# Will this change to a Trainium2 kernel pass its check?

The kernel runs 3 model parts in a row (dcn, ernie, nllbd) on the 8 cores of one Trainium2 chip. It is written with Tile and Bass and kept as a source tree under src/, which a build step joins into one file. The check builds it, runs it in the instruction-level simulator with the race detector on, and compares the outputs with a reference. The source before the change passes.

## The change

~~~diff
--- a/src/common/exchange.py
+++ b/src/common/exchange.py
@@ -5,6 +5,7 @@
 from src.common.dims import CORES, GROUPS
 POOL = mybir.EngineType.Pool
 FIXED, RATE = 3.0, 0.15e6
+AHEAD = 2.0
 ALL_ENGINES = 16
 def address(arm, rank: int):
     logical = arm.logical - arm.logical % CORES + rank
@@ -19,40 +20,43 @@
         self.kit, self.cc, self.landings = kit, cc, landings
         self.sem = dict(zip(landings, cc.sems, strict=True))
         self.arrival: dict[str, float] = {}
-        self.rings_free, self.window_end = 0.0, 0.0
+        self.rings_free = 0.0
+        self.quiet, self.next_send = 0.0, 0.0
         self.deferred: list = []
-    def window(self, microseconds: float, behind) -> None:
+    def fence(self, behind) -> None:
         kit = self.kit
         fence = kit.nc.gpsimd.memset(kit.sb("fence")[:], 0.0)
         sync = mybir.DependencyInfo(mybir.DependencyClass.Sync, mybir.DependencyReason.DATA)
         kit.tc.add_manual_dep(fence.ins, behind.ins.name, sync, reason="sends behind a landed exchange")
-        self.window_end = kit.clock.now + microseconds
-        self._send_deferred()
-    def _fits(self, name: str) -> bool:
-        start = max(self.kit.clock.now, self.rings_free)
-        return self.kit.long_done or start + self.landings[name].nbytes() / RATE < self.window_end
-    def _send_deferred(self) -> None:
-        while self.deferred and self._fits(self.deferred[0][0]):
+    def send_deferred(self) -> None:
+        kit, now = self.kit, self.kit.clock.now
+        while self.deferred and (kit.long_done or self.quiet <= now < self.next_send - AHEAD):
             name, src, form = self.deferred.pop(0)
-            self._broadcast(name, src, False, **form)
-    def _broadcast(self, name: str, src, fill: bool, **form) -> None:
-        if fill:
-            self.deferred.append((name, src, form))
-            self._send_deferred()
-            return
+            self._send(name, src, form)
+    def _send(self, name: str, src, form: dict) -> None:
         out, sem = self.landings[name], self.sem[name]
         inc = self.cc.remote_dma_broadcast_einops(out, src, remote_sem=sem, **form)
         self.cc.wait_inc(sem, inc, acquire=[out])
         start = max(self.kit.clock.now, self.rings_free)
         self.rings_free = start + out.nbytes() / RATE
         self.arrival[name] = self.rings_free + FIXED
+    def _broadcast(self, name: str, src, fill: bool, **form) -> None:
+        if fill:
+            self.deferred.append((name, src, form))
+            self.send_deferred()
+            return
+        self._send(name, src, form)
+        if name in self.kit.expected:
+            self.arrival[name] = self.kit.clock.now + self.kit.expected[name]
+        self.quiet = self.arrival[name]
+        self.next_send = self.quiet + self.kit.windows.get(name, 0.0)
     def gather(self, name: str, src, pattern: str, sizes=None, fill: bool = False) -> None:
         self._broadcast(name, src, fill, repeat=pattern, sizes=sizes)
     def scatter(self, name: str, src, pattern: str, sizes=None, fill: bool = False) -> None:
         self._broadcast(name, src, fill, rearrange=pattern, sizes=sizes)
     def landed(self, name: str, share: float = 0.0):
         while name not in self.arrival:
-            self._send_deferred()
+            self.send_deferred()
             assert name in self.arrival or not self.kit.long_done, f"{name} is never sent"
             if name not in self.arrival:
                 yield 0.0, 1.0, 0.0
--- a/src/common/kit.py
+++ b/src/common/kit.py
@@ -17,6 +17,7 @@
         self.stream, self.pipeline = Stream(self, loads), Pipeline(self)
         self.sb, self.ring = self.arena.sb, self.arena.ring
         self.windows: dict[str, float] = {}
+        self.expected: dict[str, float] = {}
         self.hooks: dict[str, list] = {}
         self.landed: list = []
         self.log: list[tuple[str, float]] = []
@@ -38,12 +39,13 @@
         return self.arena.slots[slot].born in self.entered
     def event(self, name: str, inst=None) -> None:
         self.stream.event(name, inst)
-        if name in self.windows:
+        if name in self.hooks:
             self.landed.append((name, inst))
-    def open_windows(self) -> None:
+    def call_hooks(self) -> None:
         while self.landed:
             name, inst = self.landed.pop(0)
-            self.net.window(self.windows[name], inst)
-            for send in self.hooks.get(name, []):
+            self.net.fence(inst)
+            for send in self.hooks[name]:
                 send()
+        self.net.send_deferred()
 
--- a/src/common/weave.py
+++ b/src/common/weave.py
@@ -6,14 +6,15 @@
 REST = 1.0
 LEAST = 1.8
 class Fill:
-    def __init__(self, clock: Clock, chain):
-        self.clock, self.chain, self.light, self.ready = clock, chain, False, 0.0
+    def __init__(self, clock: Clock, chain, after_unit):
+        self.clock, self.chain, self.after_unit, self.light, self.ready = clock, chain, after_unit, False, 0.0
         self.in_light = False
     def spend(self, budget: float, end: float, only_light: bool) -> None:
         self.in_light = only_light
         while budget > 0.0 and self.ready < max(end, self.clock.now + 0.1) and not (only_light and not self.light):
             self.clock.now = max(self.clock.now, self.ready)
             unit = next(self.chain, None)
+            self.after_unit()
             if unit is None:
                 return
             busy, gap, *network = unit
--- a/src/ernie/enter.py
+++ b/src/ernie/enter.py
@@ -20,9 +20,9 @@
         cols = slice(part * SHARE, (part + 1) * SHARE)
         over = rstd[:, cols].unsqueeze(1).broadcast_to([P, KD, SHARE])
         nc.vector.tensor_tensor(out=kit.sb(f"ernie.hT.{'abc'[part]}")[:], in0=yT[:, :, cols], in1=over, op=ALU.mult)
-        if part < 2:
+        if part == 0:
             gather(kit, part)
 def gather(kit, part: int) -> None:
     name = "abc"[part]
-    kit.net.gather(f"ernie.hT.all.{name}", kit.sb(f"ernie.hT.{name}")[:], "R p k t -> S p R k t", fill=part == 1)
+    kit.net.gather(f"ernie.hT.all.{name}", kit.sb(f"ernie.hT.{name}")[:], "R p k t -> S p R k t", fill=part > 0)
 
--- a/src/nllbd/plan.py
+++ b/src/nllbd/plan.py
@@ -13,9 +13,9 @@
     narrow = {"wq": "qkv", "wk": "qkv", "wv": "qkv", "wcq": "cq", "wck": "ckv", "wcv": "ckv"}
     return [Slot(f"nllbd.{n}", (P, KD, P), BF16, "ernie.o.a" if last != "ckv" else "dcn.c2", f"nllbd.{last}") for n, last in narrow.items()] + [
         Slot("nllbd.wo", (P, KD, D), BF16, "ernie.up.a", "nllbd.o"),
-        Slot("nllbd.wco", (P, KD, D), BF16, "nllbd.o", "nllbd.co"),
+        Slot("nllbd.wco", (P, KD, D), BF16, "nllbd.attn", "nllbd.co"),
         Slot("nllbd.wup", (P, KD, HIDDEN), BF16, "nllbd.in", "nllbd.up"),
-        Slot("nllbd.wd", (P, CORES, KH, P), BF16, "nllbd.o", "nllbd.down"),
+        Slot("nllbd.wd", (P, CORES, KH, P), BF16, "nllbd.in", "nllbd.down"),
         Slot("nllbd.mem", (P, MEM_BLOCKS, D), BF16, "dcn.c2", "nllbd.mem"),
         Slot("nllbd.memT", (P, KD, MEMORY), BF16, "nllbd.mem", "nllbd.ckv"),
         Slot("nllbd.ckT", (P, MEMORY), BF16, "nllbd.ckv", "nllbd.cattn"),
--- a/src/plan.py
+++ b/src/plan.py
@@ -32,11 +32,12 @@
     return [
         *d["c0"], *d["cols"],
         *held("dcn.x", d["d1"][:1]), *d["d1"][1:], *d["d2"][:1], *d["c1"], *d["d2"][1:], *d["d3"], *d["rows"][:1], *d["c2"], *d["rows"][1:],
-        *e["cols"], *e["rope"], *n["vectors"][:1], *n["vectors"][2:], *e["heads"], *n["memory"], *e["out"][:1],
-        *held("ernie.hT.a", e["out"][1:], e["up"]),
-        *held("ernie.mix.a", n["vectors"][1:2], e["down"], n["narrow"]),
-        *held("ernie.h2T.a", n["own"]),
-        *held("nllbd.in", n["mlp"][:1]),
-        *held("nllbd.mix.own", n["cross"], n["mlp"][1:]),
+        *e["cols"], *e["rope"], *n["vectors"][:1], *n["vectors"][2:], *e["heads"], *n["memory"], *e["out"][:2],
+        *held("ernie.hT.a", e["out"][2:]),
+        *held("ernie.mix.a", n["vectors"][1:2], e["up"], e["down"]),
+        *held("ernie.h2T.a", n["narrow"]),
+        *held("ernie.part.a", n["own"]),
+        *held("nllbd.in", n["cross"], n["mlp"][:1]),
+        *held("nllbd.mix.own", n["mlp"][1:]),
     ]
 
--- a/src/schedule.py
+++ b/src/schedule.py
@@ -16,9 +16,9 @@
 from src.nllbd import leave as nllbd_leave
 from src.nllbd import mlp as nllbd_mlp
 OUTPUTS = {"out0": (4, SHARE), "out1.a": (1, SHARE // 2), "out1.e": (1, SHARE // 2), "out1.b": (1, SHARE), "out1.c": (1, SHARE)}
-WINDOWS = {
-    "ernie.hT.a": 8.0, "ernie.mix.a": 7.0, "ernie.h2T.a": 6.5, "ernie.part.a": 3.5, "nllbd.in": 14.0,
-    "nllbd.mix.own": 15.0, "nllbd.mix.cross": 14.0,
+EXPECTED = {
+    "ernie.hT.all.a": (9.0, 10.0), "ernie.mix.in.a": (4.5, 7.5), "ernie.h2T.all.a": (5.0, 7.0), "ernie.part.in.a": (5.0, 3.5),
+    "nllbd.in": (4.0, 14.0), "nllbd.mix.own": (4.0, 18.0), "nllbd.mix.cross": (4.0, 14.0), "nllbd.hid.all": (9.0, 3.0),
 }
 def run(tc, ins, outs) -> None:
     with tc.sbuf_pool(name="sbuf", bufs=1) as sbuf, tc.psum_pool(name="psum", bufs=1) as psum, tc.manual_schedule():
@@ -28,9 +28,9 @@
         landings |= {name: outputs.landing(kit, name, *sizes) for name, sizes in OUTPUTS.items()}
         with exchange.opened(kit, landings) as kit.net:
             dcn(kit)
-            kit.fill = Fill(kit.clock, filling_chain(kit))
-            kit.windows = dict(WINDOWS)
-            weave(kit.clock, long_chain(kit), kit.fill, lambda us: warm(kit, us), kit.open_windows, kit.end_long)
+            kit.fill = Fill(kit.clock, filling_chain(kit), kit.net.send_deferred)
+            kit.expected, kit.windows = ({name: times[i] for name, times in EXPECTED.items()} for i in range(2))
+            weave(kit.clock, long_chain(kit), kit.fill, lambda us: warm(kit, us), kit.call_hooks, kit.end_long)
             kit.enter("end.fill")
             kit.outputs["out1.c"].send()
             kit.outputs["out1.c"].own()
@@ -82,6 +82,7 @@
     kit.outputs = make_outputs(kit)
     y0, y1a = kit.outputs["out0"], kit.outputs["out1.a"]
     kit.hooks = {
+        "ernie.hT.a": [lambda: ernie_enter.gather(kit, 1)],
         "ernie.mix.a": [lambda: ernie_enter.gather(kit, 2)],
         "ernie.h2T.a": [lambda: y0.send(1)],
         "nllbd.in": [lambda: y0.send(1)],
~~~

## Review

The diff reworks when deferred sends go out (src/common/exchange.py), adds EXPECTED times, moves weight loads in src/plan.py and changes hooks in src/schedule.py. Starting from the hunks in src/schedule.py: which chains, hooks and sends does this file set up, and in which order do they stand?

~~~text
$ cat -n src/schedule.py | sed -n '15,94p'
15	from src.nllbd import enter as nllbd_enter
16	from src.nllbd import leave as nllbd_leave
17	from src.nllbd import mlp as nllbd_mlp
18	OUTPUTS = {"out0": (4, SHARE), "out1.a": (1, SHARE // 2), "out1.e": (1, SHARE // 2), "out1.b": (1, SHARE), "out1.c": (1, SHARE)}
19	WINDOWS = {
20	    "ernie.hT.a": 8.0, "ernie.mix.a": 7.0, "ernie.h2T.a": 6.5, "ernie.part.a": 3.5, "nllbd.in": 14.0,
21	    "nllbd.mix.own": 15.0, "nllbd.mix.cross": 14.0,
22	}
23	def run(tc, ins, outs) -> None:
24	    with tc.sbuf_pool(name="sbuf", bufs=1) as sbuf, tc.psum_pool(name="psum", bufs=1) as psum, tc.manual_schedule():
25	        kit = Kit(tc, ins, outs, sbuf, psum, plan.STAGES, plan.slots(), plan.loads())
26	        kit.vec = Vectors(kit, plan.GROUPS)
27	        landings = {name: kit.sb(name)[:] for name in plan.LANDINGS}
28	        landings |= {name: outputs.landing(kit, name, *sizes) for name, sizes in OUTPUTS.items()}
29	        with exchange.opened(kit, landings) as kit.net:
30	            dcn(kit)
31	            kit.fill = Fill(kit.clock, filling_chain(kit))
32	            kit.windows = dict(WINDOWS)
33	            weave(kit.clock, long_chain(kit), kit.fill, lambda us: warm(kit, us), kit.open_windows, kit.end_long)
34	            kit.enter("end.fill")
35	            kit.outputs["out1.c"].send()
36	            kit.outputs["out1.c"].own()
37	            nllbd_leave.finish(kit)
38	            kit.outputs["out1.c"].finish(fence=True)
39	        kit.enter("end")
40	        print("LOG", kit.clock.now, [(n, round(t, 1)) for n, t in kit.log])
41	def make_outputs(kit) -> dict:
42	    y0, ya, yb, yc = (kit.sb(name) for name in ("dcn.y", "ernie.y.a", "ernie.y.b", "ernie.y.c"))
43	    half, out = SHARE // 2, lambda name, *args, **more: outputs.Output(kit, name, *args, **more)
44	    every = [
45	        out("out0", y0[:], 0, 0, blocks=4, pieces=4),
46	        out("out1.a", ya[:], 1, 0, part=(1, 2)),
47	        out("out1.e", yb[:half, :], 1, 0, part=(0, 2)),
48	        out("out1.b", yb[half:, :], 1, 1),
49	        out("out1.c", yc[:], 1, 2),
50	    ]
51	    return {o.name: o for o in every}
52	def dcn(kit) -> None:
53	    consts.make(kit)
54	    dcn_enter.load(kit)
55	    kit.enter("dcn.in")
56	    warm(kit, 5.0)
57	    turns = kit.ring(2, 4)
58	    dcn_enter.turned(kit, turns, 0)
59	    kit.enter("dcn.c0")
60	    tiles = cross.start(kit, kit.ring(0, 2))
61	    dcn_enter.turned(kit, turns, 1)
62	    dcn_enter.own_channels(kit)
63	    kit.vec.turn("dcn.cols", kit.ring(6, 1))
64	    cross.run(kit, 0, tiles)
65	    kit.enter("dcn.d1")
66	    deep.first(kit, kit.ring(2, 4))
67	    kit.enter("dcn.d2")
68	    sums = deep.start_second(kit, kit.ring(2, 2))
69	    kit.enter("dcn.c1")
70	    cross.run(kit, 1, pairs.banks(kit.ring(0, 2), 4))
71	    deep.second(kit, sums)
72	    kit.enter("dcn.d3")
73	    sums = deep.last(kit, kit.ring(4, 4))
74	    kit.enter("dcn.c2")
75	    tail.cross(kit, kit.ring(0, 4))
76	    tail.norm(kit)
77	    rope.double(kit)
78	    warm(kit, 3.0)
79	    tail.finish(kit, sums)
80	def long_chain(kit):
81	    high, landed = kit.ring(6, 2), kit.net.landed
82	    kit.outputs = make_outputs(kit)
83	    y0, y1a = kit.outputs["out0"], kit.outputs["out1.a"]
84	    kit.hooks = {
85	        "ernie.mix.a": [lambda: ernie_enter.gather(kit, 2)],
86	        "ernie.h2T.a": [lambda: y0.send(1)],
87	        "nllbd.in": [lambda: y0.send(1)],
88	        "nllbd.mix.own": [lambda: y0.send(2), lambda: y1a.send(1)],
89	    }
90	    def stage(name: str, chain):
91	        kit.enter(name)
92	        yield from chain
93	    yield from stage("ernie.norm", ernie_enter.run(kit, kit.ring(0, 4)))
94	    kit.vec.turn("ernie.cols", kit.ring(6, 1))
~~~

Lines 84 to 89 of src/schedule.py hold the hooks and lines 30 to 33 the weave, but the lines shown stop at 94, inside long_chain. Reading on from there: which stages does the long chain run, and which units stand in filling_chain?

~~~text
$ cat -n src/schedule.py | sed -n '93,170p'
93	    yield from stage("ernie.norm", ernie_enter.run(kit, kit.ring(0, 4)))
94	    kit.vec.turn("ernie.cols", kit.ring(6, 1))
95	    for name in ("wk", "wq", "wv"):
96	        scale_rows(kit, kit.sb(f"ernie.{name}"), range(8), "ernie_g_a", kit.nc.scalar.mul)
97	    rope.tables(kit, kit.ring(2, 2))
98	    kit.vec.turn("nllbd.turned", kit.ring(7, 1))
99	    yield 2.0, 0.0
100	    yield from stage("nllbd.mem", memory.turned(kit, kit.ring(0, 4)))
101	    yield from landed("ernie.hT.all.a")
102	    yield from stage("ernie.qkv.a", qkv.run(kit, kit.ring(4, 4), QUERIES["a"]))
103	    yield from stage("ernie.attn.a", attention.attend(kit, "a", (0,), kit.ring(4, 2), kit.ring(6, 1), kit.ring(7, 1)))
104	    attention.send(kit, A)
105	    yield from landed("ernie.mix.in.a", 5.5)
106	    to_scale = [(kit.sb(f"ernie.{name}"), k) for name in ("wg", "wu") for k in range(8)]
107	    def scale_some(count: int = 4) -> None:
108	        for _ in range(min(count, len(to_scale))):
109	            weight, k = to_scale.pop(0)
110	            scale_rows(kit, weight, [k], "ernie_g_m", kit.nc.vector.tensor_scalar_mul)
111	    yield from stage("ernie.o.a", oproj.run(kit, high, A, beside=scale_some))
112	    scale_some(16)
113	    yield from landed("ernie.h2T.all.a", 6.0)
114	    kit.vec.turn("nllbd.norms", high)
115	    yield from stage("ernie.up.a", mlp.up(kit, high, A))
116	    yield from stage("ernie.down.a", mlp.down(kit, high, A))
117	    y0.own()
118	    yield from landed("ernie.part.in.a", 8.0)
119	    yield from stage("ernie.out.a", ernie_leave.run(kit, high, A))
120	    yield from stage("nllbd.in", nllbd_enter.run(kit))
121	    yield from landed("nllbd.in", 6.0)
122	    yield 0.0, 1.5
123	    yield from narrow.norm(kit, high, kit.sb("nllbd.in"), "a", parts=2)
124	    yield from stage("nllbd.qkv", narrow.qkv(kit, high))
125	    yield from stage("nllbd.attn", attend.own(kit, high))
126	    yield from landed("nllbd.mix.own", 7.0)
127	    yield from stage("nllbd.o", residual.run(kit, high, "o", kit.sb("nllbd.in")))
128	    yield from stage("nllbd.cq", narrow.norm(kit, high, kit.sb("nllbd.x"), "c"))
129	    yield from narrow.cross_q(kit, high)
130	    yield from stage("nllbd.cattn", attend.cross(kit, high))
131	    yield from landed("nllbd.mix.cross", 6.0)
132	    yield from stage("nllbd.co", residual.run(kit, high, "co", kit.sb("nllbd.x")))
133	    yield from stage("nllbd.up", narrow.norm(kit, high, kit.sb("nllbd.x"), "m"))
134	    yield from nllbd_mlp.up(kit, high)
135	    y0.finish()
136	    y1a.own()
137	    y1a.finish()
138	    yield from landed("nllbd.hid.all", 10.0)
139	    yield from stage("nllbd.down", nllbd_mlp.down(kit, high))
140	    yield from stage("nllbd.out", nllbd_leave.send(kit))
141	def filling_chain(kit):
142	    low, most, landed = kit.ring(0, 4), kit.ring(0, 5), kit.net.landed
143	    def stage(name: str, chain, light: bool = False):
144	        kit.fill.light = light
145	        yield 0.0, 0.0
146	        kit.enter(name)
147	        yield from chain
148	    low_attention = kit.ring(0, 4), kit.ring(4, 1), kit.ring(5, 1)
149	    yield from stage("ernie.qkv.e", qkv.run(kit, low, QUERIES["e"]))
150	    yield from stage("ernie.attn.e", attention.attend(kit, "e", (1,), *low_attention))
151	    yield from landed("ernie.hT.all.b")
152	    yield from stage("ernie.qkv.b", qkv.run(kit, low, QUERIES["b"]))
153	    yield from stage("ernie.attn.b", attention.attend(kit, "b", (2, 3), *low_attention))
154	    attention.send(kit, B)
155	    yield from stage("nllbd.ckv", memory.products(kit, low), light=True)
156	    yield from landed("ernie.hT.all.c")
157	    yield from stage("ernie.qkv.c", qkv.run(kit, low, QUERIES["c"]))
158	    yield from landed("ernie.mix.in.b")
159	    yield from stage("ernie.o.b", oproj.run(kit, most, B), light=True)
160	    yield from stage("ernie.attn.c", attention.attend(kit, "c", (4, 5), *low_attention))
161	    attention.send(kit, C)
162	    yield from landed("ernie.h2T.all.b")
163	    yield from stage("ernie.up.b", mlp.up(kit, most, B), light=True)
164	    yield from stage("ernie.down.b", mlp.down(kit, most, B), light=True)
165	    yield from landed("ernie.mix.in.c")
166	    yield from stage("ernie.o.c", oproj.run(kit, most, C), light=True)
167	    yield from landed("ernie.part.in.b")
168	    yield from stage("ernie.out.b", ernie_leave.run(kit, most, B))
169	    for name in ("out1.e", "out1.b"):
170	        kit.outputs[name].send()
~~~

Lines 93 to 140 of src/schedule.py give the long chain's order, and 149 to 170 the fill units as far as the listing goes. The src/plan.py hunk moves the ernie up and nllbd narrow loads behind later events, and the cross load from nllbd.mix.own to the earlier nllbd.in. How does src/plan.py define held, STAGES, the slots and the load order before the change?

~~~text
$ cat -n src/plan.py | sed -n '1,60p'
1	from dataclasses import replace
2	from src.common import consts
3	from src.common.arena import Stage
4	from src.dcn import plan as dcn
5	from src.ernie import plan as ernie
6	from src.nllbd import plan as nllbd
7	LONG = [
8	    ("dcn.in", 0, 8), ("dcn.c0", 8, 13), ("dcn.d1", 12, 22), ("dcn.d2", 21, 36), ("dcn.c1", 25, 36),
9	    ("dcn.d3", 35, 40), ("dcn.c2", 39, 52), ("ernie.norm", 51, 58), ("nllbd.mem", 55, 63), ("ernie.qkv.a", 60, 67),
10	    ("ernie.attn.a", 64, 75), ("ernie.o.a", 72, 84), ("ernie.up.a", 81, 90), ("ernie.down.a", 87, 98),
11	    ("ernie.out.a", 95, 101), ("nllbd.in", 98, 112), ("nllbd.qkv", 109, 114), ("nllbd.attn", 111, 125),
12	    ("nllbd.o", 122, 131), ("nllbd.cq", 128, 137), ("nllbd.cattn", 134, 147), ("nllbd.co", 144, 153),
13	    ("nllbd.up", 150, 166), ("nllbd.down", 163, 172), ("nllbd.out", 168, 175), ("end", 170, 175),
14	]
15	FILL = [
16	    ("ernie.qkv.e", 70, 76), ("ernie.attn.e", 73, 82), ("ernie.qkv.b", 79, 88), ("ernie.attn.b", 85, 100),
17	    ("nllbd.ckv", 97, 104), ("ernie.qkv.c", 101, 110), ("ernie.o.b", 107, 118), ("ernie.attn.c", 115, 128),
18	    ("ernie.up.b", 125, 140), ("ernie.down.b", 137, 147), ("ernie.o.c", 144, 154), ("ernie.out.b", 151, 158),
19	    ("ernie.up.c", 155, 165), ("ernie.down.c", 162, 170), ("ernie.out.c", 167, 175), ("end.fill", 170, 175),
20	]
21	STAGES = [Stage(*s) for s in LONG] + [Stage(*s, fills=True) for s in FILL]
22	FIRST, LAST = "dcn.in", "end"
23	GROUPS = [*dcn.GROUPS, *ernie.GROUPS, *nllbd.GROUPS]
24	LANDING = "dcn.in"
25	LANDINGS = [s.name for s in (*dcn.landings(LANDING), *ernie.landings(LANDING), *nllbd.landings(LANDING))]
26	def slots():
27	    shared = [*consts.slots(FIRST, LAST, "ernie.qkv.c", "ernie.norm"), *(slot for group in GROUPS for slot in group.slots())]
28	    return shared + dcn.slots() + dcn.landings(LANDING) + ernie.slots() + ernie.landings(LANDING) + nllbd.slots() + nllbd.landings(LANDING)
29	def loads():
30	    d, e, n = dcn.loads(), ernie.loads(), nllbd.loads()
31	    held = lambda event, *groups: [replace(load, after=event) for group in groups for load in group]
32	    return [
33	        *d["c0"], *d["cols"],
34	        *held("dcn.x", d["d1"][:1]), *d["d1"][1:], *d["d2"][:1], *d["c1"], *d["d2"][1:], *d["d3"], *d["rows"][:1], *d["c2"], *d["rows"][1:],
35	        *e["cols"], *e["rope"], *n["vectors"][:1], *n["vectors"][2:], *e["heads"], *n["memory"], *e["out"][:1],
36	        *held("ernie.hT.a", e["out"][1:], e["up"]),
37	        *held("ernie.mix.a", n["vectors"][1:2], e["down"], n["narrow"]),
38	        *held("ernie.h2T.a", n["own"]),
39	        *held("nllbd.in", n["mlp"][:1]),
40	        *held("nllbd.mix.own", n["cross"], n["mlp"][1:]),
41	    ]
~~~

The kit.py hunk names Stream and stream.event. Where in src/common are the classes Stream and Arena, and the event code?

~~~text
$ grep -rnE 'class |def |held|after_unit|\.windows|open_windows' src/common
src/common/mm.py:5:def busy(count: int, columns: int) -> float:
src/common/mm.py:7:def accumulate(nc, out, pairs, first: bool = True, last: bool = True):
src/common/mm.py:12:def in_units(nc, out, pairs, columns: int, unit: float = 0.9, started=None):
src/common/mm.py:21:def turn(kit, ps, src, rows: int) -> None:
src/common/mm.py:23:def channel_major(kit, ring, weight, k_tiles: int, n_tiles: int, rhs, tokens: int, evict, per_bank: int = 0) -> None:
src/common/mm.py:31:def token_major(kit, ps, lhsT, k_tiles: int, weight, rows=()):
src/common/mm.py:36:def scale_rows(kit, weight, k_tiles, gain: str, multiply) -> None:
src/common/mm.py:39:def warm(kit, microseconds: float) -> None:
src/common/kit.py:6:def whole(tensor):
src/common/kit.py:8:class Kit:
src/common/kit.py:9:    def __init__(self, tc, ins, outs, sbuf, psum, stages, slots, loads):
src/common/kit.py:19:        self.windows: dict[str, float] = {}
src/common/kit.py:30:    def enter(self, stage: str) -> None:
src/common/kit.py:35:    def end_long(self) -> None:
src/common/kit.py:37:    def born(self, slot: str) -> bool:
src/common/kit.py:39:    def event(self, name: str, inst=None) -> None:
src/common/kit.py:41:        if name in self.windows:
src/common/kit.py:43:    def open_windows(self) -> None:
src/common/kit.py:46:            self.net.window(self.windows[name], inst)
src/common/outputs.py:4:def landing(kit, name: str, blocks: int, rows: int):
src/common/outputs.py:6:class Output:
src/common/outputs.py:7:    def __init__(self, kit, name: str, rows, index: int, first: int, blocks: int = 1, part: tuple = (0, 1), pieces: int = 1):
src/common/outputs.py:13:    def send(self, count: int = 99) -> None:
src/common/outputs.py:20:    def own(self) -> None:
src/common/outputs.py:22:    def finish(self, fence: bool = False) -> None:
src/common/arena.py:6:class Stage:
src/common/arena.py:12:class Slot:
src/common/arena.py:20:    def stride(self) -> int:
src/common/arena.py:26:    def nbytes(self) -> int:
src/common/arena.py:28:def place(slots: list[Slot], stages: list[Stage], margins=MARGINS[-1]) -> tuple[dict[str, int], int]:
src/common/arena.py:36:    def before(x, y) -> bool:
src/common/arena.py:41:    def apart(x, y) -> bool:
src/common/arena.py:56:class Ring:
src/common/arena.py:57:    def __init__(self, arena: "Arena", first: int, count: int):
src/common/arena.py:60:    def next(self, shape, dtype, name: str = "ps"):
src/common/arena.py:70:class Arena:
src/common/arena.py:71:    def __init__(self, sbuf, psum, slots: list[Slot], stages: list[Stage], limit: int):
src/common/arena.py:80:    def sb(self, name: str, copy: int = 0):
src/common/arena.py:88:    def bank(self, bank: int, shape, dtype, name: str):
src/common/arena.py:91:    def ring(self, first: int, count: int) -> Ring:
(109 lines in all)
~~~

src/plan.py lines 31 to 41 show that held replaces the after field, and lines 7 to 20 place stages on a time line; the grep was cut at 40 of 109 lines and did not reach Stream. kit.py in the diff calls self.stream.event, so: how does src/common/stream.py pick, hold and order loads?

~~~text
$ cat -n src/common/stream.py | sed -n '1,80p'
1	from dataclasses import dataclass
2	from concourse import mybir
3	from src.common.dims import spans
4	RING = 8
5	PACKET = 1 << 18
6	@dataclass(frozen=True)
7	class Load:
8	    slot: str
9	    parts: tuple
10	    after: str = ""
11	class Stream:
12	    def __init__(self, kit, loads: list[Load]):
13	        self.kit, self.waiting, self.count = kit, list(loads), 0
14	        self.sems = [kit.tc.alloc_semaphore(f"stream{i}") for i in range(RING)]
15	        self.seen: dict[str, object] = {}
16	    def pump(self) -> None:
17	        kit = self.kit
18	        while self.waiting:
19	            load = self.waiting[0]
20	            if not kit.born(load.slot) or (load.after and load.after not in self.seen):
21	                return
22	            self.waiting.pop(0)
23	            self.issue(load)
24	    def issue(self, load: Load) -> None:
25	        kit, tile, sem = self.kit, self.kit.sb(load.slot), self.sems[self.count % RING]
26	        self.count += 1
27	        parts = [(part(tile), source(kit)) for part, source in load.parts]
28	        parts = [piece for out, src in parts for piece in packets(out, src)]
29	        with kit.tc.tile_critical(name=load.slot.replace(".", "_"), done={(sem, 16 * len(parts)): [tile]}):
30	            for out, src in parts:
31	                kit.nc.sync.dma_start(out=out, in_=src).then_inc(sem, 16)
32	            section = kit.tc.active_crit_inst
33	        if load.after and self.seen[load.after]:
34	            sync = mybir.DependencyInfo(mybir.DependencyClass.Sync, mybir.DependencyReason.DATA)
35	            kit.tc.add_manual_dep(section, self.seen[load.after], sync, reason="load held back for an exchange")
36	    def event(self, name: str, inst=None) -> None:
37	        self.seen[name] = inst.ins.name if inst is not None else ""
38	        self.pump()
39	def packets(out, src) -> list:
40	    if out.shape[0] != 128 or len(out.shape) < 3:
41	        return [(out, src)]
42	    step = max(1, PACKET * out.shape[1] // out.nbytes())
43	    return [(out[:, a : a + n], src[:, a : a + n]) for a, n in spans(out.shape[1], step)]
44	def whole(slot: str, source, after: str = "") -> Load:
45	    return Load(slot, ((lambda tile: tile[:], source),), after)
46	def blocks(slot: str, name: str, k_tiles: int, first: int, width: int, row: int = 0) -> Load:
47	    def source(kit):
48	        rows = kit.ins[name][row : row + k_tiles * 128, first : first + width]
49	        return rows.rearrange("(k p) n -> p k n", p=128)
50	    return whole(slot, source)
~~~

src/common/stream.py lines 18 to 23 issue loads first in, first out and stop at a slot not yet born or an event not yet seen. The src/plan.py hunk keys loads on events. Where is each event raised, and where does beside sit around it?

~~~text
$ grep -rnE '\.event\(|beside|\.landings\(|stream\.pump|\.turn\(\"|def turn\(|vectors\"\]|\"vectors\"' src
src/ernie/mlp.py:20:            landed = (lambda inst: kit.event(f"ernie.h2T.{c.name}", inst)) if m == i == 0 else None
src/ernie/leave.py:7:    landed = lambda inst: kit.event(f"ernie.part.{c.name}", inst)
src/ernie/qkv.py:19:    landed = (lambda inst: kit.event(f"ernie.hT.{q.name}", inst)) if q.keys else None
src/ernie/oproj.py:5:def run(kit, ring, c, beside=lambda: None):
src/ernie/oproj.py:12:        landed = (lambda inst: kit.event(f"ernie.mix.{c.name}", inst)) if n == 0 else None
src/ernie/oproj.py:15:    beside()
src/ernie/oproj.py:20:    beside()
src/nllbd/plan.py:55:        "vectors": [g.load() for g in GROUPS],
src/nllbd/enter.py:6:    kit.event("nllbd.in", first)
src/nllbd/residual.py:17:            kit.event("nllbd.mix.own" if name == "o" else "nllbd.mix.cross", first)
src/schedule.py:63:    kit.vec.turn("dcn.cols", kit.ring(6, 1))
src/schedule.py:94:    kit.vec.turn("ernie.cols", kit.ring(6, 1))
src/schedule.py:98:    kit.vec.turn("nllbd.turned", kit.ring(7, 1))
src/schedule.py:111:    yield from stage("ernie.o.a", oproj.run(kit, high, A, beside=scale_some))
src/schedule.py:114:    kit.vec.turn("nllbd.norms", high)
src/dcn/enter.py:12:    kit.event("dcn.x", last)
src/common/mm.py:21:def turn(kit, ps, src, rows: int) -> None:
src/common/kit.py:34:        self.stream.pump()
src/common/kit.py:40:        self.stream.event(name, inst)
src/common/vectors.py:41:    def turn(self, group: str, ring) -> None:
src/plan.py:25:LANDINGS = [s.name for s in (*dcn.landings(LANDING), *ernie.landings(LANDING), *nllbd.landings(LANDING))]
src/plan.py:28:    return shared + dcn.slots() + dcn.landings(LANDING) + ernie.slots() + ernie.landings(LANDING) + nllbd.slots() + nllbd.landings(LANDING)
src/plan.py:35:        *e["cols"], *e["rope"], *n["vectors"][:1], *n["vectors"][2:], *e["heads"], *n["memory"], *e["out"][:1],
src/plan.py:37:        *held("ernie.mix.a", n["vectors"][1:2], e["down"], n["narrow"]),
~~~

The hunk in src/nllbd/plan.py moves the birth of nllbd.wco and nllbd.wd, and nllbd.loads feeds the order in src/plan.py. Which slots do the vectors, narrow, own, cross and mlp loads fill, and when is each of those slots born?

~~~text
$ cat -n src/nllbd/plan.py | sed -n '1,75p'
1	from src.common.arena import Slot
2	from src.common.dims import BF16, CORES, D, F32, KD, P
3	from src.common.stream import blocks, whole
4	from src.common.vectors import Group
5	from src.nllbd.config import ALL_HIDDEN, HEADS, HIDDEN, MEM_BLOCKS, MEMORY, TOKENS
6	GROUPS = [
7	    Group("nllbd.turned", {f"nllbd_b_{n}": P for n in ("q", "k", "cq", "ck")}, "dcn.in", "ernie.norm", "nllbd.cq"),
8	    Group("nllbd.norms", {**{f"nllbd_{v}_{n}": D for n in "acm" for v in "gb"}, "nllbd_b_up": HIDDEN}, "ernie.qkv.a", "ernie.up.a", "nllbd.up"),
9	    Group("nllbd.rows", {"nllbd_b_cv": P, "nllbd_b_v": P, "nllbd_b_o": D, "nllbd_b_co": D, "nllbd_b_down": P}, "dcn.in", "", "nllbd.down"),
10	]
11	KH = HIDDEN // P
12	def slots() -> list[Slot]:
13	    narrow = {"wq": "qkv", "wk": "qkv", "wv": "qkv", "wcq": "cq", "wck": "ckv", "wcv": "ckv"}
14	    return [Slot(f"nllbd.{n}", (P, KD, P), BF16, "ernie.o.a" if last != "ckv" else "dcn.c2", f"nllbd.{last}") for n, last in narrow.items()] + [
15	        Slot("nllbd.wo", (P, KD, D), BF16, "ernie.up.a", "nllbd.o"),
16	        Slot("nllbd.wco", (P, KD, D), BF16, "nllbd.o", "nllbd.co"),
17	        Slot("nllbd.wup", (P, KD, HIDDEN), BF16, "nllbd.in", "nllbd.up"),
18	        Slot("nllbd.wd", (P, CORES, KH, P), BF16, "nllbd.o", "nllbd.down"),
19	        Slot("nllbd.mem", (P, MEM_BLOCKS, D), BF16, "dcn.c2", "nllbd.mem"),
20	        Slot("nllbd.memT", (P, KD, MEMORY), BF16, "nllbd.mem", "nllbd.ckv"),
21	        Slot("nllbd.ckT", (P, MEMORY), BF16, "nllbd.ckv", "nllbd.cattn"),
22	        Slot("nllbd.cv", (P, MEM_BLOCKS, P), BF16, "nllbd.ckv", "nllbd.cattn"),
23	        Slot("nllbd.x", (TOKENS, D), F32, "nllbd.o", "nllbd.out"),
24	        Slot("nllbd.stat", (TOKENS, 4, 6), F32, "nllbd.in", "nllbd.up"),
25	        Slot("nllbd.mv", (TOKENS, 2), F32, "nllbd.in", "nllbd.up"),
26	        Slot("nllbd.rstd", (TOKENS, 1), F32, "nllbd.in", "nllbd.up"),
27	        Slot("nllbd.h", (TOKENS, D), BF16, "nllbd.in", "nllbd.up"),
28	        Slot("nllbd.hT", (P, KD, TOKENS), BF16, "nllbd.in", "nllbd.up"),
29	        Slot("nllbd.qT", (P, TOKENS), BF16, "nllbd.qkv", "nllbd.cattn"),
30	        Slot("nllbd.kT", (P, TOKENS), BF16, "nllbd.qkv", "nllbd.attn"),
31	        Slot("nllbd.v", (TOKENS, P), BF16, "nllbd.qkv", "nllbd.attn"),
32	        Slot("nllbd.p", (TOKENS, HEADS, MEMORY), BF16, "nllbd.attn", "nllbd.cattn"),
33	        Slot("nllbd.pT", (P, HEADS, MEM_BLOCKS, TOKENS), BF16, "nllbd.attn", "nllbd.cattn"),
34	        Slot("nllbd.sm", (TOKENS, 3, HEADS), F32, "nllbd.attn", "nllbd.cattn"),
35	        Slot("nllbd.mix", (P, TOKENS), BF16, "nllbd.attn", "nllbd.cattn"),
36	        Slot("nllbd.hidT", (P, KH, TOKENS), BF16, "nllbd.up", "nllbd.up"),
37	        Slot("nllbd.last", (TOKENS, P), BF16, "nllbd.down", "nllbd.out"),
38	        Slot("nllbd.y", (TOKENS, D), BF16, "nllbd.out", "nllbd.out"),
39	    ]
40	def landings(born: str) -> list[Slot]:
41	    return [
42	        Slot("nllbd.in", (P, D), BF16, born, "nllbd.o"),
43	        Slot("nllbd.mix.own", (P, CORES, TOKENS), BF16, born, "nllbd.o"),
44	        Slot("nllbd.mix.cross", (P, CORES, TOKENS), BF16, born, "nllbd.co"),
45	        Slot("nllbd.hid.all", (P, CORES, KH, TOKENS), BF16, born, "nllbd.down"),
46	        Slot("nllbd.last.all", (TOKENS, CORES, P), BF16, born, "nllbd.out"),
47	    ]
48	def loads():
49	    narrow = lambda n: blocks(f"nllbd.w{n}", f"nllbd_w_{n}", KD, 0, P)
50	    wd = lambda kit: kit.ins["nllbd_w_down"].rearrange("(r c p) n -> p r c n", p=P, c=KH)
51	    mem = lambda kit: kit.ins["nllbd_mem"].rearrange("(b p) d -> p b d", p=P)
52	    assert ALL_HIDDEN == CORES * HIDDEN
53	    memory = [narrow("ck"), narrow("cv"), whole("nllbd.mem", mem)]
54	    return {
55	        "vectors": [g.load() for g in GROUPS],
56	        "memory": memory,
57	        "narrow": [narrow(n) for n in ("q", "k", "v", "cq")],
58	        "own": [blocks("nllbd.wo", "nllbd_w_o", KD, 0, D)],
59	        "cross": [blocks("nllbd.wco", "nllbd_w_co", KD, 0, D)],
60	        "mlp": [blocks("nllbd.wup", "nllbd_w_up", KD, 0, HIDDEN), whole("nllbd.wd", wd)],
61	    }
~~~

src/nllbd/plan.py lines 8 and 14 to 18 give the births: norms at ernie.qkv.a, narrow at ernie.o.a, wo at ernie.up.a; the grep shows ernie.mix.a raised in src/ernie/oproj.py line 12 and ernie.h2T.a in src/ernie/mlp.py line 20. The deepest hunk is exchange.py: what does a send there reserve, wait on and order?

~~~text
$ cat -n src/common/exchange.py | sed -n '8,87p'
8	ALL_ENGINES = 16
9	def address(arm, rank: int):
10	    logical = arm.logical - arm.logical % CORES + rank
11	    return PhysicalAddress.from_phys(logical_to_physical_core_id(logical, arm.node_id_4), node_id=arm.node_id_4)
12	def target(arm, rank: int) -> dict:
13	    pa = address(arm, rank)
14	    return {"pid": pa.pnc, "routing_id": pa.rid, "dma_engine_mask": get_dma_mask_from_physical(arm.pa.phys, pa.phys)}
15	def incoming(arm, rank: int) -> int:
16	    return get_dma_mask_from_physical(address(arm, rank).phys, arm.pa.phys).bit_count()
17	class Exchange:
18	    def __init__(self, kit, cc, landings: dict):
19	        self.kit, self.cc, self.landings = kit, cc, landings
20	        self.sem = dict(zip(landings, cc.sems, strict=True))
21	        self.arrival: dict[str, float] = {}
22	        self.rings_free, self.window_end = 0.0, 0.0
23	        self.deferred: list = []
24	    def window(self, microseconds: float, behind) -> None:
25	        kit = self.kit
26	        fence = kit.nc.gpsimd.memset(kit.sb("fence")[:], 0.0)
27	        sync = mybir.DependencyInfo(mybir.DependencyClass.Sync, mybir.DependencyReason.DATA)
28	        kit.tc.add_manual_dep(fence.ins, behind.ins.name, sync, reason="sends behind a landed exchange")
29	        self.window_end = kit.clock.now + microseconds
30	        self._send_deferred()
31	    def _fits(self, name: str) -> bool:
32	        start = max(self.kit.clock.now, self.rings_free)
33	        return self.kit.long_done or start + self.landings[name].nbytes() / RATE < self.window_end
34	    def _send_deferred(self) -> None:
35	        while self.deferred and self._fits(self.deferred[0][0]):
36	            name, src, form = self.deferred.pop(0)
37	            self._broadcast(name, src, False, **form)
38	    def _broadcast(self, name: str, src, fill: bool, **form) -> None:
39	        if fill:
40	            self.deferred.append((name, src, form))
41	            self._send_deferred()
42	            return
43	        out, sem = self.landings[name], self.sem[name]
44	        inc = self.cc.remote_dma_broadcast_einops(out, src, remote_sem=sem, **form)
45	        self.cc.wait_inc(sem, inc, acquire=[out])
46	        start = max(self.kit.clock.now, self.rings_free)
47	        self.rings_free = start + out.nbytes() / RATE
48	        self.arrival[name] = self.rings_free + FIXED
49	    def gather(self, name: str, src, pattern: str, sizes=None, fill: bool = False) -> None:
50	        self._broadcast(name, src, fill, repeat=pattern, sizes=sizes)
51	    def scatter(self, name: str, src, pattern: str, sizes=None, fill: bool = False) -> None:
52	        self._broadcast(name, src, fill, rearrange=pattern, sizes=sizes)
53	    def landed(self, name: str, share: float = 0.0):
54	        while name not in self.arrival:
55	            self._send_deferred()
56	            assert name in self.arrival or not self.kit.long_done, f"{name} is never sent"
57	            if name not in self.arrival:
58	                yield 0.0, 1.0, 0.0
59	        yield from self.kit.clock.until(self.arrival[name], share)
60	    def swap_pairs(self, name: str, pieces: list) -> None:
61	        out, sem = self.landings[name], self.sem[name]
62	        for arm in self.kit.tc.SwitchCoreId([POOL]):
63	            for piece, src in pieces:
64	                self.cc.remote_dma(piece(out), src, remote_sem=sem, **target(arm, arm.logical % CORES ^ 1))
65	        self.cc.wait_inc(sem, ALL_ENGINES * len(pieces), acquire=[out])
66	    def to_first(self, name: str, piece, src) -> None:
67	        sem = self.sem[name]
68	        for arm in self.kit.tc.SwitchCoreId([POOL]):
69	            rank = arm.logical % CORES
70	            if rank:
71	                self.cc.remote_dma(piece(rank), src, remote_sem=sem, **target(arm, 0))
72	        self.rings_free = max(self.kit.clock.now, self.rings_free) + (CORES - 1) * src.nbytes() / RATE
73	    def end_first(self, name: str, pieces: int) -> None:
74	        out, sem = self.landings[name], self.sem[name]
75	        for arm in self.kit.tc.SwitchCoreId([POOL]):
76	            if arm.logical % CORES == 0:
77	                self.cc.wait_inc(sem, pieces * sum(incoming(arm, r) for r in range(1, CORES)), acquire=[out])
78	@contextmanager
79	def opened(kit, landings: dict):
80	    with kit.tc.collective(replica_groups=GROUPS, shared_outs=list(landings.values()), sems=len(landings)) as cc:
81	        yield Exchange(kit, cc, landings)
~~~

The src/plan.py hunk takes ernie out[:2], out[2:], up and down, and the enter.py hunk newly defers the gather of hT.c, beside that of hT.b, which was deferred before. From src/plan.py line 5: until which stage do the sources ernie.hT.b and ernie.hT.c live?

~~~text
$ cat -n src/ernie/plan.py | sed -n '1,80p'
1	from src.common.arena import Slot
2	from src.common.dims import BF16, CORES, D, F32, HALF, KD, P, SHARE
3	from src.common.stream import blocks
4	from src.common.vectors import Group
5	from src.ernie import rope
6	from src.ernie.config import A, ALL_HEADS, BLOCKS, C, CHUNKS, HEADS, HIDDEN, MINE, PARTS, QUERIES, TOKENS
7	GROUPS = [Group("ernie.cols", {"ernie_g_a": D, "ernie_g_m": D}, "dcn.in", "ernie.norm", "ernie.o.a")]
8	KH = HIDDEN // P
9	WIDE = SHARE * CORES
10	def query_slots(q) -> list[Slot]:
11	    at = lambda name: f"ernie.{name}.{q.name}"
12	    n = WIDE if q.keys else CORES * q.share
13	    return [
14	        Slot(at("raw"), (P, n), BF16, at("qkv"), at("qkv"), copies=3),
15	        Slot(at("rope"), (P, n), BF16, at("qkv"), at("qkv"), copies=4),
16	        *([Slot(at("vT"), (P, n), BF16, at("qkv"), at("qkv"))] if q.keys else []),
17	    ]
18	def attention_slots(name: str, keys: int) -> list[Slot]:
19	    at = lambda part: f"ernie.{part}.{name}"
20	    return [
21	        Slot(at("p"), (P, 1, keys * P), BF16, at("attn"), at("attn"), copies=3),
22	        Slot(at("pT"), (P, keys, HEADS, P), BF16, at("attn"), at("attn"), copies=2),
23	        Slot(at("sm"), (P, 3, 1), F32, at("attn"), at("attn"), copies=4),
24	    ]
25	def chunk_slots(c) -> list[Slot]:
26	    at = lambda name: f"ernie.{name}.{c.name}"
27	    first_mix = {"a": "ernie.attn.a", "b": "ernie.attn.e", "c": "ernie.attn.c"}[c.name]
28	    return [
29	        Slot(at("mix"), (P, CORES, HEADS, c.share), BF16, first_mix, at("o")),
30	        Slot(at("x1T"), (P, KD, c.share), F32, at("o"), at("out")),
31	        Slot(at("sq"), (P, KD, c.share), BF16, at("o"), at("o")),
32	        Slot(at("ms"), (c.share, 1), F32, at("o"), at("o")),
33	        Slot(at("diag"), (c.share, c.share), F32, at("o"), at("o")),
34	        Slot(at("h2T"), (P, KD, c.share), BF16, at("o"), at("up")),
35	        Slot(at("th"), (P, c.tokens), F32, at("up"), at("up"), copies=2),
36	        Slot(at("act"), (P, c.tokens), F32, at("up"), at("up"), copies=2),
37	        Slot(at("hidT"), (P, KH, c.tokens), BF16, at("up"), at("down")),
38	        Slot(at("part"), (P, CORES, KD, c.share), BF16, at("down"), at("out")),
39	        Slot(at("yT"), (P, KD, c.share), BF16, at("out"), at("out")),
40	        Slot(at("y"), (c.share, D), BF16, at("out"), "end" if c is A else "end.fill"),
41	    ]
42	def landings(born: str) -> list[Slot]:
43	    out = [Slot(f"ernie.hT.all.{name}", (P, CORES, KD, SHARE), BF16, born, f"ernie.qkv.{last}") for name, last in zip("abc", "ebc")]
44	    for c in CHUNKS:
45	        at = lambda name: f"ernie.{name}.{c.name}"
46	        out += [
47	            Slot(at("mix.in"), (P, CORES, HEADS, c.share), BF16, born, at("o")),
48	            Slot(at("h2T.all"), (P, CORES, KD, c.share), BF16, born, at("up")),
49	            Slot(at("part.in"), (P, CORES, KD, c.share), BF16, born, at("out")),
50	        ]
51	    return out
52	def slots() -> list[Slot]:
53	    qkv, attn = "ernie.qkv.c", "ernie.attn.c"
54	    out = [slot for q in QUERIES.values() for slot in query_slots(q)] + [slot for c in CHUNKS for slot in chunk_slots(c)]
55	    out += [slot for name, keys in (("a", 2), ("e", 2), ("b", 4), ("c", BLOCKS)) for slot in attention_slots(name, keys)]
56	    return out + [
57	        *(Slot(f"ernie.hT.{name}", (P, KD, SHARE), BF16, "ernie.norm", "ernie.attn.a") for name in "abc"[:PARTS]),
58	        Slot("ernie.wq", (P, KD, HEADS * P), BF16, "dcn.in", qkv),
59	        Slot("ernie.wk", (P, KD, P), BF16, "dcn.in", qkv),
60	        Slot("ernie.wv", (P, KD, P), BF16, "dcn.in", qkv),
61	        *(Slot(f"ernie.wo.{i}", (P, ALL_HEADS // 4, D), BF16, "dcn.c2" if i < 2 else "ernie.norm", f"ernie.o.{C.name}") for i in range(4)),
62	        Slot("ernie.wg", (P, KD, HIDDEN), BF16, "ernie.norm", f"ernie.up.{C.name}"),
63	        Slot("ernie.wu", (P, KD, HIDDEN), BF16, "ernie.norm", f"ernie.up.{C.name}"),
64	        Slot("ernie.wd", (P, KH, D), BF16, "dcn.c2", f"ernie.down.{C.name}"),
65	        Slot("ernie.cs", (P, 2, BLOCKS, 64), BF16, "dcn.in", "ernie.norm"),
66	        Slot("ernie.cs2", (P, 2, BLOCKS, 64, 2), BF16, "dcn.c2", "ernie.norm"),
67	        Slot("ernie.cosT", (P, TOKENS), BF16, "ernie.norm", qkv),
68	        Slot("ernie.sinT", (P, TOKENS), BF16, "ernie.norm", qkv),
69	        Slot("ernie.y0T", (P, KD, MINE), BF16, "ernie.norm", f"ernie.o.{C.name}"),
70	        Slot("ernie.junk", (P, HALF), BF16, "dcn.c2", "dcn.c2", copies=2),
71	        Slot("ernie.ss", (P, 2), F32, "dcn.c2", "ernie.norm"),
72	        Slot("ernie.diag", (P, MINE), F32, "ernie.norm", "ernie.norm"),
73	        Slot("ernie.qT", (P, HEADS, TOKENS), BF16, "ernie.qkv.a", attn),
74	        Slot("ernie.kT", (P, TOKENS), BF16, "ernie.qkv.a", attn),
75	        Slot("ernie.v", (P, BLOCKS, P), BF16, "ernie.qkv.a", attn),
76	    ]
77	def loads():
78	    heads = [blocks("ernie.wk", "ernie_w_k", KD, 0, P), blocks("ernie.wq", "ernie_w_q", KD, 0, HEADS * P), blocks("ernie.wv", "ernie_w_v", KD, 0, P)]
79	    return {
80	        "cols": [g.load() for g in GROUPS],
~~~

exchange.py gives each landing its own semaphore (line 20), and the src of the deferred gathers of hT.b and hT.c lives to ernie.attn.a (src/ernie/plan.py line 57) while src/schedule.py sends ernie.hT.c from the ernie.mix.a hook. The src/nllbd/plan.py hunk births wco and wd earlier. How does src/common/arena.py place slots, which stages may share bytes, and what happens when they do not fit?

~~~text
$ cat -n src/common/arena.py | sed -n '1,80p'
1	from dataclasses import dataclass
2	from src.common.dims import BANK, BANKS, P, size_of
3	ALIGN = 32
4	MARGINS = ((16.0, 20.0), (12.0, 15.0), (8.0, 15.0), (5.0, 12.0), (1.0, 10.0))
5	@dataclass(frozen=True)
6	class Stage:
7	    name: str
8	    start: float
9	    end: float
10	    fills: bool = False
11	@dataclass(frozen=True)
12	class Slot:
13	    name: str
14	    shape: tuple
15	    dtype: object
16	    born: str
17	    dies: str
18	    copies: int = 1
19	    @property
20	    def stride(self) -> int:
21	        n = size_of(self.dtype)
22	        for d in self.shape[1:]:
23	            n *= d
24	        return -(-n // ALIGN) * ALIGN
25	    @property
26	    def nbytes(self) -> int:
27	        return self.stride * self.copies
28	def place(slots: list[Slot], stages: list[Stage], margins=MARGINS[-1]) -> tuple[dict[str, int], int]:
29	    near, far = margins
30	    at = {s.name: (i, s) for i, s in enumerate(stages)}
31	    life = {}
32	    for s in slots:
33	        (a, born), (b, dies) = at[s.born], at[s.dies]
34	        assert s.name not in life and born.start <= dies.end, s.name
35	        life[s.name] = (a, born, b, dies)
36	    def before(x, y) -> bool:
37	        (_, _, end, dies), (start, born, _, _) = x, y
38	        if dies.fills == born.fills:
39	            return end < start and dies.end + near <= born.start
40	        return dies.end + far <= born.start
41	    def apart(x, y) -> bool:
42	        return before(x, y) or before(y, x)
43	    done: list[tuple[int, int, tuple]] = []
44	    offsets = {}
45	    for slot in sorted(slots, key=lambda s: (-s.nbytes, life[s.name][0], life[s.name][2])):
46	        mine = life[slot.name]
47	        busy = sorted((lo, hi) for lo, hi, other in done if not apart(mine, other))
48	        start = 0
49	        for lo, hi in busy:
50	            if start + slot.nbytes <= lo:
51	                break
52	            start = max(start, hi)
53	        offsets[slot.name] = start
54	        done.append((start, start + slot.nbytes, mine))
55	    return offsets, max(hi for _, hi, _ in done)
56	class Ring:
57	    def __init__(self, arena: "Arena", first: int, count: int):
58	        assert first + count <= BANKS
59	        self.arena, self.first, self.count, self.turn = arena, first, count, 0
60	    def next(self, shape, dtype, name: str = "ps"):
61	        nbytes = size_of(dtype)
62	        for d in shape[1:]:
63	            nbytes *= d
64	        wide = -(-nbytes // BANK)
65	        if self.turn % self.count + wide > self.count:
66	            self.turn = 0
67	        bank = self.first + self.turn % self.count
68	        self.turn = (self.turn + wide) % self.count
69	        return self.arena.bank(bank, shape, dtype, name)
70	class Arena:
71	    def __init__(self, sbuf, psum, slots: list[Slot], stages: list[Stage], limit: int):
72	        self.sbuf, self.psum = sbuf, psum
73	        self.slots = {s.name: s for s in slots}
74	        for margins in MARGINS:
75	            self.offsets, self.total = place(slots, stages, margins)
76	            if self.total <= limit:
77	                break
78	        assert self.total <= limit, f"the plan takes {self.total} bytes of a partition, {limit} are there"
79	        self.tiles: dict[tuple[str, int], object] = {}
80	    def sb(self, name: str, copy: int = 0):
~~~

Under the change the norms load stands ahead of ernie up in src/plan.py, and src/schedule.py line 114 turns the group. The grep put turn at line 41 of src/common/vectors.py. Which tiles does a turn read and write, and with what lifetimes?

~~~text
$ cat -n src/common/vectors.py | sed -n '1,65p'
1	from dataclasses import dataclass
2	from src.common.arena import Slot
3	from src.common.dims import BF16, F32, P
4	from src.common.stream import Load
5	@dataclass(frozen=True)
6	class Group:
7	    name: str
8	    vectors: dict
9	    born: str
10	    turned: str
11	    dies: str
12	    @property
13	    def unit(self) -> int:
14	        return P if self.turned else 1
15	    @property
16	    def at(self) -> dict[str, int]:
17	        places, place = {}, 0
18	        for name, length in self.vectors.items():
19	            places[name] = place
20	            place += length // self.unit
21	        return places
22	    @property
23	    def size(self) -> int:
24	        return sum(self.vectors.values()) // self.unit
25	    def slots(self) -> list[Slot]:
26	        if not self.turned:
27	            return [Slot(self.name, (1, self.size), BF16, self.born, self.dies)]
28	        raw = Slot(f"{self.name}.raw", (self.size, P), BF16, self.born, self.turned)
29	        return [raw, Slot(self.name, (P, self.size), F32, self.turned, self.dies)]
30	    def load(self) -> Load:
31	        def part(name: str):
32	            a, n = self.at[name], self.vectors[name] // self.unit
33	            if self.turned:
34	                return lambda tile: tile[a : a + n, :], lambda kit: kit.ins[name].rearrange("(k p) -> k p", p=P)
35	            return lambda tile: tile[:, a : a + n], lambda kit: kit.ins[name].unsqueeze(0)
36	        return Load(f"{self.name}.raw" if self.turned else self.name, tuple(part(name) for name in self.vectors))
37	class Vectors:
38	    def __init__(self, kit, groups: list[Group]):
39	        self.kit, self.groups = kit, {g.name: g for g in groups}
40	        self.home = {name: g for g in groups for name in g.vectors}
41	    def turn(self, group: str, ring) -> None:
42	        kit, n = self.kit, self.groups[group].size
43	        ps = ring.next((P, n), BF16)
44	        kit.nc.tensor.transpose(out=ps[:], in_=kit.sb(f"{group}.raw")[:], identity=kit.sb("ident")[:n, :n])
45	        kit.nc.vector.tensor_copy(out=kit.sb(group)[:], in_=ps[:])
46	    def col(self, name: str, k: int):
47	        group = self.home[name]
48	        i = group.at[name] + k
49	        return self.kit.sb(group.name)[:, i : i + 1]
50	    def row(self, name: str, start: int, width: int):
51	        group = self.home[name]
52	        a = group.at[name] + start
53	        return self.kit.sb(group.name)[:, a : a + width]
~~~

Lines 74 to 78 of arena.py refuse a plan when the tightest margins fail; vectors.py line 44 reads the raw tile that the norms load fills. In src/ernie/oproj.py, does the ernie.mix.a callback run before beside() at line 15, and which sizes and limit across src decide whether wco and wd still fit?

~~~text
$ grep -rnE 'beside|landed *=|landed\(inst|[( ]landed\)|started|limit|LIMIT|KiB|HIDDEN[A-Z_, ]* = |ALL_HEADS[A-Z_, ]* = |^[A-Z, ]*\bD\b[A-Z, ]* = |open_windows|Arena\(|on_first|first_inst|fill=' src
src/ernie/config.py:9:ALL_HEADS = 16
src/ernie/config.py:10:HIDDEN = 384
src/ernie/mlp.py:20:            landed = (lambda inst: kit.event(f"ernie.h2T.{c.name}", inst)) if m == i == 0 else None
src/ernie/mlp.py:22:            for unit in in_units(nc, ps[:, i, :], pairs, n, started=landed):
src/ernie/mlp.py:42:    kit.net.scatter(f"ernie.part.in.{c.name}", part[:], "R p S n t -> S p R n t", fill=c.fills)
src/ernie/leave.py:7:    landed = lambda inst: kit.event(f"ernie.part.{c.name}", inst)
src/ernie/leave.py:9:    yield from in_units(nc, ps[:], pairs, KD * c.share, started=landed)
src/ernie/enter.py:27:    kit.net.gather(f"ernie.hT.all.{name}", kit.sb(f"ernie.hT.{name}")[:], "R p k t -> S p R k t", fill=part == 1)
src/ernie/attention.py:61:    kit.net.scatter(f"ernie.mix.in.{c.name}", kit.sb(f"ernie.mix.{c.name}")[:], "R p S h t -> S p R h t", fill=c.fills)
src/ernie/qkv.py:12:    def project(weight, rhs, n: int, started=None):
src/ernie/qkv.py:14:        yield from in_units(nc, ps[:], [(weight[:, k, :], rhs(k)) for k in range(KD)], n, started=started)
src/ernie/qkv.py:19:    landed = (lambda inst: kit.event(f"ernie.hT.{q.name}", inst)) if q.keys else None
src/ernie/oproj.py:5:def run(kit, ring, c, beside=lambda: None):
src/ernie/oproj.py:12:        landed = (lambda inst: kit.event(f"ernie.mix.{c.name}", inst)) if n == 0 else None
src/ernie/oproj.py:13:        yield from in_units(nc, ps[:, n, :], pairs, max(c.share, 54), started=landed)
src/ernie/oproj.py:15:    beside()
src/ernie/oproj.py:20:    beside()
src/ernie/oproj.py:24:    kit.net.gather(f"ernie.h2T.all.{c.name}", h2T[:], "R p k t -> S p R k t", fill=c.fills)
src/nllbd/config.py:6:HIDDEN = 512
src/nllbd/config.py:7:ALL_HIDDEN = 4096
src/schedule.py:33:            weave(kit.clock, long_chain(kit), kit.fill, lambda us: warm(kit, us), kit.open_windows, kit.end_long)
src/schedule.py:81:    high, landed = kit.ring(6, 2), kit.net.landed
src/schedule.py:111:    yield from stage("ernie.o.a", oproj.run(kit, high, A, beside=scale_some))
src/schedule.py:142:    low, most, landed = kit.ring(0, 4), kit.ring(0, 5), kit.net.landed
src/dcn/config.py:3:HIDDEN = 1024
src/common/mm.py:12:def in_units(nc, out, pairs, columns: int, unit: float = 0.9, started=None):
src/common/mm.py:18:        if started and a == 0:
src/common/mm.py:19:            started(first)
src/common/kit.py:5:SBUF_LIMIT = 207 * 1024
src/common/kit.py:16:        self.arena = Arena(sbuf, psum, slots, stages, SBUF_LIMIT)
src/common/kit.py:43:    def open_windows(self) -> None:
src/common/arena.py:71:    def __init__(self, sbuf, psum, slots: list[Slot], stages: list[Stage], limit: int):
src/common/arena.py:76:            if self.total <= limit:
src/common/arena.py:78:        assert self.total <= limit, f"the plan takes {self.total} bytes of a partition, {limit} are there"
src/common/dims.py:7:D = 1024
src/common/consts.py:26:    nc.gpsimd.affine_select(out=ident[:], in_=ones[:], pattern=[[-1, P]], compare_op=ALU.is_equal, fill=0.0, base=0, channel_multiplier=1)
src/common/consts.py:32:        nc.gpsimd.affine_select(out=out, in_=out, pattern=[[-1, P]], compare_op=ALU.is_ge, fill=MASKED, base=-(i % 2), channel_multiplier=1)
src/common/consts.py:36:    nc.gpsimd.affine_select(out=swap[:, :, 0], in_=swap[:, :, 0], pattern=half, compare_op=ALU.is_equal, fill=0.0, base=-1, channel_multiplier=1)
src/common/consts.py:37:    nc.gpsimd.affine_select(out=swap[:, :, 1], in_=swap[:, :, 1], pattern=half, compare_op=ALU.is_equal, fill=0.0, base=0, channel_multiplier=1)
~~~

The grep answered yes: src/common/mm.py lines 18 and 19 run the callback at the first part, src/ernie/oproj.py line 13 passes it and beside() stands at 15. It gave the limit of 207 * 1024 bytes, D 1024 and HIDDEN 384 and 512, but not the full placement, so memory stays open. Does the check pass on the changed kernel?

## Verdict

1. The change sends deferred exchanges by quiet and next_send after every fill unit, defers hT.c, hooks hT.b, and holds the loads of ernie up, narrow, wo and wco, and one ernie out load, to other events or to none. Births of wco and wd move earlier.
2. Unwritten wg/wu: the loads were held to ernie.hT.a, now to ernie.mix.a. stream.py 18-23 issues in order; oproj.py 12-13 with mm.py 18-19 raises the event before beside() at 15 scales them. Closed.
3. Norms: still held to ernie.mix.a and now ahead of up, so issued before the turn at schedule.py 114. Narrow follows at ernie.h2T.a (mlp.py 20), before schedule.py 123-124. Closed.
4. wup stands behind wco; wco is born at nllbd.attn, before schedule.py 133. The queue stands at wco from the event nllbd.in until nllbd.attn is entered, and then goes on to wup ahead of line 133.
5. Deferred source reused: hT.b and hT.c die at ernie.attn.a (ernie/plan.py 57). hT.c is deferred in the ernie.mix.a hook, and the send needs quiet <= now < next_send - 2.0 unless kit.long_done is set; its long wait reaches quiet first, so it likely leaves at once. Not proven; weighed small.
6. Counts: each landing has its own semaphore (exchange.py 20). The stream's ring of 8 (stream.py 25) pairs other loads; how Tile orders these was not read. Open.
7. Memory: wco is 8*1024*2 = 16384 bytes, wd 8*4*128*2 = 8192. arena.py 74-78 retries smaller margins below 207*1024 bytes. Placement was not computed; open, the heaviest risk, likely fits.

Forecast: passes.

## The check

~~~text
tile_stack_dcn_ernie_nllbd.py: 41 modules, 1714 lines
Relative error of output 0 in the simulator: 3.301e-03
Relative error of output 1 in the simulator: 4.629e-03
Relative error of output 2 in the simulator: 5.743e-03
1 passed
~~~

## What the pass rests on

The check passed, with relative errors 3.301e-03, 4.629e-03 and 5.743e-03. The wait of most weight looks like the ernie.mix.a hold on ernie up, ahead of scale_some at src/schedule.py 107 to 111. How do the library sources treat a read of a tile that nothing has written: at the build or in the run?

~~~text
$ grep -rnE 'uninitialized|potentially conflicting|never written|before (it is|being) written|read before' lib/concourse
(library or docs, not printed)
~~~

src/schedule.py line 111 scales through scale_rows, defined at src/common/mm.py line 36. Does that function read and write the weight tile in place, and which engine calls and readers of wg and wu exist in src?

~~~text
$ grep -rnE 'scale_rows|multiply\(|ernie\.w[gu]|"wg"|"wu"' src
src/ernie/mlp.py:6:    nc, wg, wu, hid = kit.nc, kit.sb("ernie.wg"), kit.sb("ernie.wu"), kit.sb(f"ernie.hidT.{c.name}")
src/ernie/mlp.py:9:    def multiply(m: int, ps) -> None:
src/ernie/mlp.py:16:            multiply(*pending.pop(0))
src/ernie/plan.py:62:        Slot("ernie.wg", (P, KD, HIDDEN), BF16, "ernie.norm", f"ernie.up.{C.name}"),
src/ernie/plan.py:63:        Slot("ernie.wu", (P, KD, HIDDEN), BF16, "ernie.norm", f"ernie.up.{C.name}"),
src/ernie/plan.py:84:        "up": [blocks("ernie.wg", "ernie_w_gate", KD, 0, HIDDEN), blocks("ernie.wu", "ernie_w_up", KD, 0, HIDDEN)],
src/schedule.py:5:from src.common.mm import scale_rows, warm
src/schedule.py:97:        scale_rows(kit, kit.sb(f"ernie.{name}"), range(8), "ernie_g_a", kit.nc.scalar.mul)
src/schedule.py:107:    to_scale = [(kit.sb(f"ernie.{name}"), k) for name in ("wg", "wu") for k in range(8)]
src/schedule.py:111:            scale_rows(kit, weight, [k], "ernie_g_m", kit.nc.vector.tensor_scalar_mul)
src/common/mm.py:36:def scale_rows(kit, weight, k_tiles, gain: str, multiply) -> None:
src/common/mm.py:38:        multiply(weight[:, k, :], weight[:, k, :], kit.vec.col(gain, k))
~~~

The lib grep named the simulator's option for uninitialized reads, in lib/concourse/bass_interp_rust.pyi lines 453 and 465, and not a build-time rule. src/common/mm.py line 38 multiplies weight[:, k, :] in place. Does the kernel fail when ernie up is held to ernie.h2T.a, the event of src/ernie/mlp.py line 20, behind the scaling?

The event that holds the ernie up loads places them in program order. At ernie.mix.a they are issued at the first part of oproj, before beside() at src/ernie/oproj.py line 15 scales ernie.wg in place. Held to ernie.h2T.a, raised in mlp.up, they are issued after scale_some has run through wg and wu. The vector engine should then read bytes of ernie.wg that no load has written through that tensor, and the simulator's read check should stop the run.

~~~diff
--- a/src/plan.py
+++ b/src/plan.py
@@ -34,8 +34,8 @@
         *held("dcn.x", d["d1"][:1]), *d["d1"][1:], *d["d2"][:1], *d["c1"], *d["d2"][1:], *d["d3"], *d["rows"][:1], *d["c2"], *d["rows"][1:],
         *e["cols"], *e["rope"], *n["vectors"][:1], *n["vectors"][2:], *e["heads"], *n["memory"], *e["out"][:2],
         *held("ernie.hT.a", e["out"][2:]),
-        *held("ernie.mix.a", n["vectors"][1:2], e["up"], e["down"]),
-        *held("ernie.h2T.a", n["narrow"]),
+        *held("ernie.mix.a", n["vectors"][1:2], e["down"]),
+        *held("ernie.h2T.a", e["up"], n["narrow"]),
         *held("ernie.part.a", n["own"]),
         *held("nllbd.in", n["cross"], n["mlp"][:1]),
         *held("nllbd.mix.own", n["mlp"][1:]),
~~~

Bad read: the run should stop at the in-place multiply of ernie.wg in scale_rows (src/common/mm.py line 38), with a message of uninitialized or conflicting SBUF bytes; the build should go through.

~~~text
tile_stack_dcn_ernie_nllbd.py: 41 modules, 1714 lines
E   concourse.bass_interp.WorkerFailure: Worker process crashed during simulation: 1 (exit code 1), 2 (exit code 1), 3 (exit code 1), 4 (exit code 1), 5 (exit code 1), 6 (exit code 1), 7 (exit code 1), 8 (exit code 1)
E   Worker 1 raised RuntimeError: Attempt to read data for sbuf tensor ernie_wg_0_4284 (id: 128) accessed memory that's potentially conflicting with
E     - dcn_h1T_0_1497 (debug: Some(OpDebugInfo(OpDebugInfoData { op_name: None, tensorizer_id: None, filename: Some("tile_stack_dcn_ernie_nllbd.py"), lineno: Some(110), bass_funcname: Some("common_arena__Arena.sb"), kernel_name: Some("test_tile_stack_dcn_ernie_nllbd:timed_kernel"), 
E    [len(self.mem_ids) = 229]
E   caused by RuntimeError: in instruction I-4439: OpDebugInfo(OpDebugInfoData { op_name: None, tensorizer_id: None, filename: Some("tile_stack_dcn_ernie_nllbd.py"), lineno: Some(323), bass_funcname: Some("common_mm__scale_rows"), kernel_name: Some("test_tile_stack_dcn_ernie_nllbd:timed_kernel"), 
E   (The other workers' errors are in this exception's `raised`, and on stderr.)
1 failed
~~~

## Why

In the changed src/plan.py the ernie.wg and ernie.wu loads are held to ernie.mix.a. src/ernie/oproj.py line 13 hands that event's callback to in_units, ahead of beside() at line 15, which scales ernie.wg in place through scale_rows. The changed kernel passed. With both loads held to ernie.h2T.a, raised in src/ernie/mlp.py line 20, all eight workers crashed; worker 1 stopped in scale_rows, where the read of ernie_wg found bytes potentially conflicting with dcn_h1T. The runs do not isolate the new send rule, the stream semaphores or the earlier births of nllbd.wco and nllbd.wd. In these runs the kernel held where the event releasing the ernie.wg load came before its scaling in program order, and failed where it came after.

Read before the verdict: src/schedule.py:15-94, src/schedule.py:93-170, src/plan.py:1-60, src/common/stream.py:1-80, src/nllbd/plan.py:1-75, src/common/exchange.py:8-87, src/ernie/plan.py:1-80, src/common/arena.py:1-80, src/common/vectors.py:1-65.
